# Will this change to a Trainium2 kernel pass its check?

The kernel runs 3 model parts in a row (pe, gru, lumina) on the 8 cores of one Trainium2 chip. It is written with Tile and Bass and kept as a source tree under src/, which a build step joins into one file. The check builds it, runs it in the instruction-level simulator with the race detector on, and compares the outputs with a reference. The source before the change passes.

## The change

~~~diff
--- a/src/gru/layer.py
+++ b/src/gru/layer.py
@@ -27,5 +27,5 @@
     steps.run(k, g, entry.spread, entry.last, between)
     tables.use(k, tables.ATTENTION)
     late = output.rows(k, g, 4, 2, 0, [(k.dve, g.mul_n[5])], sb.g_y1[:, 1])
-    return g, late, lambda: output.rows(k, g, 0, 4, 2, [(k.act, g.sig_z[5])], sb.g_y1[:, 0])
+    return g, late, lambda: output.rows(k, g, 0, 4, 3, [], sb.g_y1[:, 0])
 
--- a/src/gru/plan.py
+++ b/src/gru/plan.py
@@ -5,20 +5,20 @@
 ROWS = (
     ("g_w_in", W0, (P, 6, 2304), BF, "down", "gru"),
     ("g_w_back", W0 + 27648, (P, 6, 2304), BF, "down", "gru"),
-    ("g_w_o", W0 + 55296, (P, 6, 768), BF, "down", "gru_out"),
+    ("g_w_o", W0 + 55296, (P, 6, 768), BF, "down", "l_wo"),
     ("g_h", G0, (P, 2, 192), F32, "down", "gru"),
     ("g_hb", G0 + 1536, (P, 192), BF, "down", "gru"),
     ("g_hT", G0 + 1920, (P, 6, 7, 32), BF, "down", "gru_out"),
     ("g_xT", G0 + 4608, (P, 6, 6, 32), BF, "down", "gru_out"),
     ("g_b_in", G0 + 6912, (1, 2304), BF, "down", "gru"),
-    ("g_b_o", G0 + 11520, (1, 768), BF, "down", "gru_out"),
+    ("g_b_o", G0 + 11520, (1, 768), BF, "down", "l_wo"),
     ("g_r", A0 + 25856, (P, 192), F32, "gru", "gru"),
     ("g_z", A0 + 26624, (P, 192), F32, "gru", "gru"),
     ("g_xn", A0 + 34688, (P, 2, 192), F32, "gru", "gru"),
     ("g_u", A0 + 28160, (P, 192), F32, "gru", "gru"),
     ("g_t", A0 + 28928, (P, 192), F32, "gru", "gru"),
     ("g_n", A0 + 29696, (P, 192), F32, "gru", "gru"),
-    ("g_hC", A0 + 33536, (P, 6, 6, 16), BF, "gru", "gru_out"),
-    ("g_y1", A0 + 30464, (P, 2, 768), BF, "gru", "l_in"),
+    ("g_hC", A0 + 33536, (P, 6, 6, 16), BF, "gru", "l_wo"),
+    ("g_y1", A0 + 30464, (P, 2, 768), BF, "gru", "l_wo"),
 )
 
--- a/src/lumina/layer.py
+++ b/src/lumina/layer.py
@@ -14,8 +14,7 @@
         self.batch, self.mark = enter.load_angles(k), None
     def make(self, k):
         self.mark = enter.tables(k, self.batch)
-def heads(k, angles):
-    ones = enter.blank(k)
+def heads(k, angles, ones):
     warm(k, BANK_SPARE, 8)
     h = enter.spread(k, mod.gains(k))
     turns, v = project.run(k, h, angles, ones)
--- a/src/lumina/mlp.py
+++ b/src/lumina/mlp.py
@@ -23,7 +23,7 @@
         k.dve.after(k.act, silu[j])
         hid[j] = k.dve.mark(nc.vector.tensor_mul(sb.l_hid[:, j], sb.l_sg[:, j % 2], up))
     return hid
-def run(k, x2_mark, sent):
+def run(k, x2_mark):
     nc, sb = k.nc, k.sb
     hid = hidden(k)
     k.stream.wait(k.pe, "l_down")
@@ -35,7 +35,7 @@
         for j in range(HC):
             k.pe.after(k.dve, hid[j])
             inst = nc.tensor.matmul(ps, lhsT=sb.l_w_down[:, j, m * P : (m + 1) * P], rhs=sb.l_hid[:, j], start=(j == 0), stop=(j == HC - 1))
-        spreads.append(reduce.spread(k, m, ps, k.pe.mark(inst), sent))
+        spreads.append(reduce.spread(k, m, ps, k.pe.mark(inst)))
     reduce.exchange(k, "ff", spreads, "h2")
     ff, mark = reduce.total(k, "ff", BANK_SUM, [])
     gate = mod.vector(k, GATE_M, 0, KC).unsqueeze(2).broadcast_to([P, KC, OWN])
--- a/src/lumina/output.py
+++ b/src/lumina/output.py
@@ -18,7 +18,7 @@
             k.pe.after(*spreads[m - 4])
         nc.tensor.matmul(ps, lhsT=sb.l_w_o[:, 0, cols], rhs=sb.l_mix[:, 0], start=True, stop=False)
         mark = k.pe.mark(nc.tensor.matmul(ps, lhsT=sb.l_w_o[0:64, 1, cols], rhs=sb.l_mix[0:64, 1], start=False, stop=True))
-        spreads.append(reduce.spread(k, m, ps, mark, 0))
+        spreads.append(reduce.spread(k, m, ps, mark))
     reduce.exchange(k, "att", spreads, "nall")
 def finish(k, x_mark):
     nc, sb = k.nc, k.sb
--- a/src/lumina/plan.py
+++ b/src/lumina/plan.py
@@ -58,12 +58,10 @@
     ("l_y", V0 + 29696, (P, 12, 32), BF, "l_down", "end"),
     ("l_yn", V0 + 30464, (32, 1536), BF, "l_down", "end"),
 )
-HEADS_USE = (
-    "k_mats", "k_eps", "k_minus", "v_cols", "l_mod", "l_g1", "l_g2", "l_nall", "l_hT", "l_cosT", "l_sinT",
-    "l_sq", "l_rs", "l_ln", "l_qg", "l_t1", "l_t2", "l_qa", "l_ka", "l_va", "l_PT", "l_lnr", "l_rl", "l_m2", "l_mix", "l_send", "l_recv", "l_w_qkv",
-    "l_w_o", "l_w_gate", "l_w_up", "l_w_down",
+MIDDLE_USE = (
+    "k_mats", "k_eps", "pe_y0", "g_w_o", "g_hC", "g_b_o", "g_y1", "l_mod", "l_g2", "l_recv", "l_x2", "l_xT", "l_x2b", "l_c", "l_sq2", "l_rstd",
+    "l_h2", "l_h2all",
 )
-MIDDLE_USE = ("k_mats", "k_eps", "l_mod", "l_g2", "l_recv", "l_x2", "l_xT", "l_x2b", "l_c", "l_sq2", "l_rstd", "l_h2", "l_h2all")
 TAIL_USE = (
     "k_mats", "l_mod", "l_recv", "l_x2", "l_h2all", "l_w_gate", "l_w_up", "l_w_down", "l_sg", "l_hid", "l_send", "l_c2", "l_y", "l_yn",
 )
--- a/src/lumina/reduce.py
+++ b/src/lumina/reduce.py
@@ -1,14 +1,14 @@
 from src.lumina.config import KC, OWN
-def spread(k, m, ps, mark, free):
+def spread(k, m, ps, mark):
     dst, src = k.sb.l_send[:, :, m], ps.rearrange("p (s t) -> p s t", t=OWN)
     line, copy = ((k.act, k.nc.scalar.copy), (k.dve, k.nc.vector.tensor_copy))[m % 2]
     line.after(k.pe, mark)
-    k.x.departed(line, free)
+    k.x.departed(line, k.send_free)
     return line, line.mark(copy(dst, src))
 def exchange(k, key, spreads, behind):
     for line, mark in spreads[-2:]:
         k.pool.after(line, mark)
-    k.x.scatter(key, k.sb.l_recv[:, :, :], k.sb.l_send[:, :, :, :].rearrange("p s m t -> p s (m t)"), (k.pool, behind))
+    k.send_free = k.x.scatter(key, k.sb.l_recv[:, :, :], k.sb.l_send[:, :, :, :].rearrange("p s m t -> p s (m t)"), (k.pool, behind))
 def total(k, key, bank, free):
     ps = k.sb.bank(bank)[:, 0 : KC * OWN]
     k.x.arrived(k.pe, key)
--- a/src/main.py
+++ b/src/main.py
@@ -16,7 +16,7 @@
         self.pe, self.act, self.dve = Line(tc, nc.tensor, "pe"), Line(tc, nc.scalar, "act"), Line(tc, nc.vector, "dve")
         self.pool, self.sp = Line(tc, nc.gpsimd, "pool"), Line(tc, nc.sync, "sp")
         self.stream, self.x = Stream(tc, self.sp), Exchange(tc, nc)
-        self.up_done = {}
+        self.up_done, self.send_free = {}, 0
         self.sb = Arena(tc.nc, [*consts.ROWS, *vectors.ROWS, *pe_plan.ROWS, *gru_plan.ROWS, *lumina_plan.ROWS])
         consts.name_matrices(self.sb)
 def input_shard_spec():
--- a/src/pe/plan.py
+++ b/src/pe/plan.py
@@ -40,7 +40,7 @@
     ("pe_h2", A0 + 15360, (P, 8, 160), BF, "wo", "up"),
     ("pe_rstd", A0 + 17920, (P, 2, 160), F32, "wo", "wo"),
     ("pe_hid", A0 + 29184, (P, 32, 160), BF, "up", "down"),
-    ("pe_y0", A0 + 19200, (P, 8, 160), BF, "down", "gru_out"),
+    ("pe_y0", A0 + 19200, (P, 8, 160), BF, "down", "l_wo"),
     ("pe_y0n", A0 + 21760, (P, 2, 1024), BF, "down", "gru_out"),
 )
 
--- a/src/schedule.py
+++ b/src/schedule.py
@@ -18,26 +18,26 @@
         angles = lumina.Angles(k)
         g, late, early = gru.run(k, entry)
         x = enter.norm_and_send(k, g, late)
+        ones = enter.blank(k)
         wide, narrow = mlp.rows(k, y)
+        k.pe.after(k.dve, narrow)
+        angles.make(k)
         k.x.arrived(k.pool, "nall")
         y0.send(k, 0, 128, sb.pe_y0n[:, 0], (k.act, wide))
         y0.send(k, 128, 32, sb.pe_y0n[0:32, 1], (k.dve, narrow))
+        lumina.prefetch_late(k)
+        lumina.heads(k, angles.mark, ones)
+        y0.arrived(k, k.sp)
+    with passage(k, "middle", plan.MIDDLE_USE, (y1,)):
         y1.send(k, 64, 32, sb.g_y1[0:32, 1], (k.act, late))
         y1.send(k, 0, 64, sb.g_y1[0:64, 0], (k.act, early()))
-        angles.make(k)
-    with passage(k, "heads", plan.HEADS_USE, (y0, y1)):
-        lumina.prefetch_late(k)
-        lumina.heads(k, angles.mark)
+        x2 = lumina.middle(k, x)
         y1.arrived(k, k.sp)
-        y0.arrived(k, k.sp)
-    y1.store(k, k.outs[1], 6, 0)
-    with passage(k, "middle", plan.MIDDLE_USE):
-        x2 = lumina.middle(k, x)
-        sent = k.x.sent
         k.x.arrived(k.sp, "h2")
     y0.store(k, k.outs[0], 10, 0)
+    y1.store(k, k.outs[1], 6, 0)
     with passage(k, "tail", plan.TAIL_USE, (y2,)):
-        rows = mlp_of_lumina.run(k, x2, sent)
+        rows = mlp_of_lumina.run(k, x2)
         y2.send(k, 0, 32, sb.l_yn[:, :], *rows)
         k.x.departed(k.pool, k.x.sent)
         y2.arrived(k, k.sp)
~~~

## Review

The diff moves enter.blank(k) from src/lumina/layer.py into src/schedule.py, moves angles.make(k) up there and folds the heads passage into the section before it. No line has been printed yet. What stands in src/schedule.py before the change: which passage holds these calls, which tiles does it use, and in what order do the sends, stores and waits come?

~~~text
$ cat -n src/schedule.py | sed -n '1,60p'
1	from concourse import mybir
2	from src.common.results import Rows
3	from src.common.sections import passage, trunk
4	from src.gru import layer as gru
5	from src.lumina import enter, plan
6	from src.lumina import layer as lumina
7	from src.lumina import mlp as mlp_of_lumina
8	from src.pe import layer as pe
9	from src.pe import mlp
10	def run(k):
11	    with k.tc.manual_schedule(engines={mybir.EngineType.SP}):
12	        stages(k)
13	def stages(k):
14	    sb = k.sb
15	    y0, y1, y2 = Rows(k, "y0", 160, 1024), Rows(k, "y1", 96, 768), Rows(k, "y2", 32, 1536)
16	    with trunk(k, "trunk"):
17	        y, entry = pe.run(k)
18	        angles = lumina.Angles(k)
19	        g, late, early = gru.run(k, entry)
20	        x = enter.norm_and_send(k, g, late)
21	        wide, narrow = mlp.rows(k, y)
22	        k.x.arrived(k.pool, "nall")
23	        y0.send(k, 0, 128, sb.pe_y0n[:, 0], (k.act, wide))
24	        y0.send(k, 128, 32, sb.pe_y0n[0:32, 1], (k.dve, narrow))
25	        y1.send(k, 64, 32, sb.g_y1[0:32, 1], (k.act, late))
26	        y1.send(k, 0, 64, sb.g_y1[0:64, 0], (k.act, early()))
27	        angles.make(k)
28	    with passage(k, "heads", plan.HEADS_USE, (y0, y1)):
29	        lumina.prefetch_late(k)
30	        lumina.heads(k, angles.mark)
31	        y1.arrived(k, k.sp)
32	        y0.arrived(k, k.sp)
33	    y1.store(k, k.outs[1], 6, 0)
34	    with passage(k, "middle", plan.MIDDLE_USE):
35	        x2 = lumina.middle(k, x)
36	        sent = k.x.sent
37	        k.x.arrived(k.sp, "h2")
38	    y0.store(k, k.outs[0], 10, 0)
39	    with passage(k, "tail", plan.TAIL_USE, (y2,)):
40	        rows = mlp_of_lumina.run(k, x2, sent)
41	        y2.send(k, 0, 32, sb.l_yn[:, :], *rows)
42	        k.x.departed(k.pool, k.x.sent)
43	        y2.arrived(k, k.sp)
44	    y2.store(k, k.outs[2], 2, 0)
~~~

The lines show trunk, then a heads passage with plan.HEADS_USE, a middle and a tail; y0 and y1 arrive on SP at lines 31-32. The change moves enter.blank and angles.make, both tied to src/lumina/enter.py. What do blank, load_angles, tables and norm_and_send write, on which engines, and after which waits?

~~~text
$ cat -n src/lumina/enter.py | sed -n '1,80p'
1	from src.common import consts, norm, rope
2	from src.common.lines import Batch
3	from src.common.names import ALU, P
4	from src.lumina import load, mod
5	from src.lumina.config import EPS, KC, SHIFT_A, XC
6	BANK_X, BANK_N, BANK_ANGLES = 5, 6, 7
7	def turn(k, rows, mark, bank, out, copier):
8	    ps = k.sb.bank_bf(bank)[:, 0 : XC * 32]
9	    k.pe.after(*mark)
10	    for c in range(XC):
11	        inst = k.nc.tensor.transpose(ps[:, c * 32 : (c + 1) * 32], rows[:, c * P : (c + 1) * P], k.sb.k_ident[0:32, 0:32])
12	    copier.after(k.pe, k.pe.mark(inst))
13	    copy = k.nc.scalar.copy if copier is k.act else k.nc.vector.tensor_copy
14	    return copier.mark(copy(out.rearrange("p c t -> p (c t)"), ps))
15	def norm_and_send(k, g, rows_mark):
16	    nc, sb = k.nc, k.sb
17	    y = sb.g_y1[0:32, 1]
18	    k.dve.after(k.act, rows_mark)
19	    for i in range(2):
20	        inst = nc.vector.bn_stats(sb.v_st[0:32, 0, i], y[:, 384 * i : 384 * i + 384])
21	    k.dve.chain(inst)
22	    stats = k.dve.mark(nc.vector.bn_aggr(sb.v_mv[0:32, 0], sb.v_st[0:32, 0].rearrange("p a b -> p (a b)")))
23	    rs = sb.v_rs[0:32, 0:1]
24	    k.pool.after(k.dve, stats)
25	    k.pool.chain(nc.gpsimd.tensor_scalar_add(rs, sb.v_mv[0:32, 0, 1:2], EPS))
26	    root = k.pool.mark(consts.inverse_root(k, rs, 1, 32))
27	    k.dve.after(k.pool, root)
28	    k.dve.after(k.dve, stats)
29	    n = k.dve.mark(nc.vector.tensor_scalar(out=sb.l_n[0:32, :], in0=y, scalar1=sb.v_mv[0:32, 0, 0:1], scalar2=rs, op0=ALU.subtract, op1=ALU.mult))
30	    k.pe.after(k.act, g.heads[6])
31	    k.pe.after(k.dve, g.tails[6])
32	    x = turn(k, y, (k.act, rows_mark), BANK_X, sb.l_xT[:, :, :], k.act)
33	    k.pool.after(k.dve, turn(k, sb.l_n[0:32, :], (k.dve, n), BANK_N, sb.l_nT[:, :, :], k.dve))
34	    k.x.gather("nall", sb.l_nall[:, :, :, :].rearrange("p r c t -> p r (c t)"), sb.l_nT[:, :, :].rearrange("p c t -> p (c t)"), (k.pool, "mod"))
35	    return x
36	def load_angles(k):
37	    batch = Batch(k.tc, "l_angles")
38	    k.pool.after(k.pe, k.down_done)
39	    load.angles(k, batch)
40	    return batch
41	def tables(k, batch):
42	    sb = k.sb
43	    batch.done(k.pool)
44	    angles = rope.Tables(sb.l_angx, BANK_ANGLES)
45	    angles.add(k, [(sb.l_angn[:, i], out[:, :].rearrange("p (c s b) -> p s c b", s=2, b=16)) for i, out in enumerate((sb.l_cosT, sb.l_sinT))])
46	    return angles.copied
47	def blank(k):
48	    nc, sb = k.nc, k.sb
49	    nc.vector.memset(sb.l_qa[64:128, :, :], 0.0)
50	    nc.vector.memset(sb.l_ka[64:128, :, :], 1.0)
51	    return k.dve.mark(nc.vector.memset(sb.l_va[:, :, :, :], 1.0))
52	def spread(k, gains):
53	    sb, marks = k.sb, []
54	    k.act.after(k.dve, gains)
55	    k.dve.after(k.dve, gains)
56	    for line in (k.dve, k.act):
57	        k.x.arrived(line, "nall")
58	    for c in range(KC):
59	        dst = sb.l_hT[:, c].rearrange("p (r t) -> p r t", t=32)
60	        line = (k.dve, k.act)[c % 2]
61	        marks.append((line, norm.affine(k, line, dst, sb.l_nall[:, :, c % XC], sb.l_g1[:, c : c + 1], mod.vector(k, SHIFT_A, c))))
62	    return marks
~~~

The same diff gives longer lives to g_w_o, g_b_o, g_hC, g_y1 and pe_y0 and drops HEADS_USE in src/lumina/plan.py. Which offsets and lives do the lumina tiles have there, and which of them fall on the bytes of those longer-lived tiles?

~~~text
$ cat -n src/lumina/plan.py | sed -n '1,75p'
1	from src.common.names import BF, F32, P
2	from src.pe.plan import A0
3	W0 = 68608
4	V0 = 4096
5	L0, L1 = A0, A0 + 29184 + 18048
6	ROWS = (
7	    ("l_w_qkv", W0, (P, 12, 576), BF, "down", "l_qkv"),
8	    ("l_w_o", W0 + 13824, (P, 2, 1536), BF, "down", "l_wo"),
9	    ("l_w_mod0", A0 + 29184, (P, 12, 640), BF, "wo", "wo"),
10	    ("l_w_mod3", A0 + 44544, (P, 12, 128), BF, "wo", "wo"),
11	    ("l_w_mod1", 4096, (P, 12, 256), BF, "att", "wo"),
12	    ("l_w_mod2", A0 + 20736, (P, 12, 128), BF, "wo", "wo"),
13	    ("l_w_gate", W0 + 47616, (P, 12, 512), BF, "gru", "l_ff"),
14	    ("l_w_up", W0 + 59904, (P, 12, 512), BF, "gru", "l_ff"),
15	    ("l_w_down", W0 + 72192, (P, 4, 1536), BF, "gru", "l_down"),
16	    ("l_silu", 3264, (P, 12), BF, "start", "wo"),
17	    ("l_modown", 3296, (P, 9), F32, "start", "gru"),
18	    ("l_mod", 3360, (P, 8, 9), F32, "start", "end"),
19	    ("l_g1", 3648, (P, 12), F32, "start", "end"),
20	    ("l_g2", 3712, (P, 12), F32, "start", "end"),
21	    ("l_th", 3776, (P, 12), F32, "start", "gru"),
22	    ("l_c0", 3872, (P, 12), F32, "start", "gru"),
23	    ("l_n", L0, (P, 768), BF, "l_in", "l_in"),
24	    ("l_nT", L0 + 1536, (P, 6, 32), BF, "l_in", "l_in"),
25	    ("l_nall", L0 + 7680, (P, 8, 6, 32), BF, "up", "l_in"),
26	    ("l_xT", L1, (P, 6, 32), BF, "l_in", "l_wo"),
27	    ("l_angx", W0 + 84480, (P, 8, 2, 32, 2), BF, "gru", "l_in"),
28	    ("l_angn", W0 + 86528, (P, 2, 2, 32), BF, "gru", "l_in"),
29	    ("l_cosT", W0 + 86784, (P, 256), BF, "gru", "l_qkv"),
30	    ("l_sinT", W0 + 87296, (P, 256), BF, "gru", "l_qkv"),
31	    ("l_recv", V0, (P, 8, 384), BF, "l_in", "l_down"),
32	    ("l_h2all", V0 + 6144, (P, 8, 12, 32), BF, "l_in", "l_ff"),
33	    ("l_hT", V0 + 12288, (P, 12, 256), BF, "l_in", "l_qkv"),
34	    ("l_sq", V0 + 18432, (P, 3, 256), BF, "l_qkv", "l_qkv"),
35	    ("l_rs", V0 + 19968, (P, 3, 256), F32, "l_qkv", "l_qkv"),
36	    ("l_ln", V0 + 23040, (P, 3, 256), F32, "l_qkv", "l_qkv"),
37	    ("l_qg", V0 + 26112, (P, 3, 256), BF, "l_qkv", "l_qkv"),
38	    ("l_t1", V0 + 27648, (P, 3, 256), BF, "l_qkv", "l_qkv"),
39	    ("l_t2", V0 + 29184, (P, 3, 256), BF, "l_qkv", "l_qkv"),
40	    ("l_qa", V0 + 30720, (P, 3, 256), BF, "l_in", "l_att"),
41	    ("l_ka", V0 + 32256, (P, 3, 256), BF, "l_in", "l_att"),
42	    ("l_va", V0 + 33792, (P, 2, 3, 128), BF, "l_in", "l_att"),
43	    ("l_PT", V0 + 35328, (P, 3, 2, 256), BF, "l_att", "l_att"),
44	    ("l_lnr", V0 + 38400, (P, 2, 256), F32, "l_att", "l_att"),
45	    ("l_rl", V0 + 40448, (P, 2, 256), F32, "l_att", "l_att"),
46	    ("l_m2", V0 + 42496, (P, 6), BF, "l_att", "l_att"),
47	    ("l_mix", V0 + 42528, (P, 2, 256), BF, "l_att", "l_wo"),
48	    ("l_send", V0 + 43552, (P, 8, 12, 32), BF, "l_wo", "l_down"),
49	    ("l_x2", V0 + 18432, (P, 12, 32), F32, "l_wo", "l_down"),
50	    ("l_x2b", V0 + 19968, (P, 12, 32), BF, "l_wo", "l_wo"),
51	    ("l_c", V0 + 20736, (P, 12, 32), F32, "l_wo", "l_wo"),
52	    ("l_sq2", V0 + 22272, (P, 12, 32), BF, "l_wo", "l_wo"),
53	    ("l_rstd", V0 + 23040, (P, 2, 32), F32, "l_wo", "l_wo"),
54	    ("l_h2", V0 + 23296, (P, 12, 32), BF, "l_wo", "l_wo"),
55	    ("l_hid", V0 + 24064, (P, 4, 256), BF, "l_ff", "l_down"),
56	    ("l_sg", V0 + 26112, (P, 2, 256), F32, "l_ff", "l_ff"),
57	    ("l_c2", V0 + 28160, (P, 12, 32), F32, "l_down", "l_down"),
58	    ("l_y", V0 + 29696, (P, 12, 32), BF, "l_down", "end"),
59	    ("l_yn", V0 + 30464, (32, 1536), BF, "l_down", "end"),
60	)
61	HEADS_USE = (
62	    "k_mats", "k_eps", "k_minus", "v_cols", "l_mod", "l_g1", "l_g2", "l_nall", "l_hT", "l_cosT", "l_sinT",
63	    "l_sq", "l_rs", "l_ln", "l_qg", "l_t1", "l_t2", "l_qa", "l_ka", "l_va", "l_PT", "l_lnr", "l_rl", "l_m2", "l_mix", "l_send", "l_recv", "l_w_qkv",
64	    "l_w_o", "l_w_gate", "l_w_up", "l_w_down",
65	)
66	MIDDLE_USE = ("k_mats", "k_eps", "l_mod", "l_g2", "l_recv", "l_x2", "l_xT", "l_x2b", "l_c", "l_sq2", "l_rstd", "l_h2", "l_h2all")
67	TAIL_USE = (
68	    "k_mats", "l_mod", "l_recv", "l_x2", "l_h2all", "l_w_gate", "l_w_up", "l_w_down", "l_sg", "l_hid", "l_send", "l_c2", "l_y", "l_yn",
69	)
~~~

The lines of src/lumina/enter.py show Pool waiting for the l_angles batch in tables and blank writing l_qa, l_ka and l_va on DVE; src/lumina/plan.py puts l_w_gate at W0+47616 from gru and l_xT at L1. The diff's src/gru/plan.py hunk places g_w_o and others with W0, G0 and A0: what are those values, and which rows and functions of the diff stand where?

~~~text
$ grep -rnE '^(W0|G0|A0|V0|L0)\b.*=|"gru_out"|"l_angles"|STAGES|STEPS|def (prefetch_late|middle|rows|scatter|gather|departed|arrived|copied|passage|trunk|send|copy)\b|import .*\b(A0|W0)\b' src
src/pe/norm.py:16:def rows(k, s, t):
src/pe/mlp.py:50:def rows(k, y):
src/pe/plan.py:43:    ("pe_y0", A0 + 19200, (P, 8, 160), BF, "down", "gru_out"),
src/pe/plan.py:44:    ("pe_y0n", A0 + 21760, (P, 2, 1024), BF, "down", "gru_out"),
src/gru/config.py:1:STEPS, SEQ, UNITS = 6, 16, 768
src/gru/output.py:3:def rows(k, g, first, steps, bank, free, out):
src/gru/state.py:2:from src.gru.config import EACH, FIRST_BLOCK, KC, SEQ, STEPS
src/gru/state.py:6:    src = sb.pe_y0[:, c, SEQ * FIRST_BLOCK : SEQ * (FIRST_BLOCK + STEPS)].rearrange("p (s b) -> p s b", b=SEQ)
src/gru/state.py:9:    return k.dve.mark(k.nc.vector.tensor_copy(dst, src.unsqueeze(2).broadcast_to([P, STEPS, 2, SEQ])))
src/gru/plan.py:2:from src.pe.plan import A0
src/gru/plan.py:3:W0 = 4096
src/gru/plan.py:4:G0 = A0 + 29184 + 10240
src/gru/plan.py:8:    ("g_w_o", W0 + 55296, (P, 6, 768), BF, "down", "gru_out"),
src/gru/plan.py:11:    ("g_hT", G0 + 1920, (P, 6, 7, 32), BF, "down", "gru_out"),
src/gru/plan.py:12:    ("g_xT", G0 + 4608, (P, 6, 6, 32), BF, "down", "gru_out"),
src/gru/plan.py:14:    ("g_b_o", G0 + 11520, (1, 768), BF, "down", "gru_out"),
src/gru/plan.py:21:    ("g_hC", A0 + 33536, (P, 6, 6, 16), BF, "gru", "gru_out"),
src/gru/steps.py:4:from src.gru.config import EACH, GROUPS, KC, STEPS
src/gru/steps.py:84:    for s in range(STEPS):
src/gru/steps.py:86:        if s + 1 < STEPS:
src/gru/steps.py:94:        if s + 1 < STEPS:
src/common/arena.py:4:STAGES = ("start", "qkv", "att", "wo", "up", "down", "gru", "gru_out", "l_in", "l_qkv", "l_att", "l_wo", "l_ff", "l_down", "end")
src/common/arena.py:14:    stage = STAGES.index
src/common/sections.py:2:def trunk(k, name):
src/common/sections.py:5:def passage(k, name, uses, rows=()):
src/common/results.py:8:    def send(self, k, at, n, src, *ready):
src/common/results.py:14:    def arrived(self, k, line):
src/common/exchange.py:6:    def send(self, key, dst, src, behind=None, **pattern):
src/common/exchange.py:14:    def gather(self, key, dst, src, behind=None):
src/common/exchange.py:16:    def scatter(self, key, dst, src, behind=None):
src/common/exchange.py:18:    def arrived(self, line, key):
src/common/exchange.py:23:    def departed(self, line, sent):
src/lumina/layer.py:8:def prefetch_late(k):
src/lumina/layer.py:23:def middle(k, x):
src/lumina/plan.py:2:from src.pe.plan import A0
src/lumina/plan.py:3:W0 = 68608
src/lumina/plan.py:4:V0 = 4096
src/lumina/plan.py:5:L0, L1 = A0, A0 + 29184 + 18048
src/lumina/mod.py:31:def send(k, mark, past):
src/lumina/enter.py:37:    batch = Batch(k.tc, "l_angles")
(41 lines in all)
~~~

The lines show W0 is 4096 for src/gru/plan.py and 68608 for src/lumina/plan.py, and G0 is A0+39424; A0 itself was not shown. The diff now sets k.send_free from the result of k.x.scatter. In src/common/exchange.py, what does scatter give back, which semaphore does departed wait on, and which sends raise it?

~~~text
$ cat -n src/common/exchange.py | sed -n '1,60p'
1	class Exchange:
2	    def __init__(self, tc, nc):
3	        self.tc, self.nc = tc, nc
4	        self.left, self.sent = tc.alloc_semaphore("exchange_left"), 0
5	        self.came = {}
6	    def send(self, key, dst, src, behind=None, **pattern):
7	        if behind:
8	            self.arrived(*behind)
9	        sem = self.tc.alloc_semaphore(f"came_{key}")
10	        self.nc.gpsimd.remote_dma_broadcast_einops(dst, src, sem, self.left, **pattern)
11	        self.sent += self.nc.gpsimd.remote_dma_broadcast_local_sem_inc
12	        self.came[key] = (sem, 16)
13	        return self.sent
14	    def gather(self, key, dst, src, behind=None):
15	        return self.send(key, dst, src, behind, repeat="R p f -> S p R f")
16	    def scatter(self, key, dst, src, behind=None):
17	        return self.send(key, dst, src, behind, rearrange="R p S f -> S p R f")
18	    def arrived(self, line, key):
19	        sem, value = self.came[key]
20	        if line.seen.get(key, 0) < value:
21	            line.e.wait_ge(sem, value)
22	            line.seen[key] = value
23	    def departed(self, line, sent):
24	        if line.seen.get("left", 0) < sent:
25	            line.e.wait_ge(self.left, sent)
26	            line.seen["left"] = sent
~~~

src/common/exchange.py returns the running total from every send, and departed waits on the one exchange_left semaphore that every send raises, so a wait for the att total can now come while h2 raises it. How do the libraries order the increments of one semaphore by several remote broadcasts, and when do they report a semaphore race?

~~~text
$ grep -rnE '[Ss]emaphore race|semaphore.*(race|ambig|order)|local_sem|remote_dma_broadcast|race detector|(increments?|inc) .*(order|race|meet)' docs
(library or docs, not printed)
~~~

The docs pointed to docs/trainium-docs/memories/02-psum.md:206, where two engines' accesses to the same 32-partition quadrant of one PSUM bank without an order are reported as a conflict; how shared counts are judged was not shown, so that stays open for exchange_left. enter.tables uses bank 7, and the diff's heads now follows it in the same trunk section with warm(k, BANK_SPARE, 8). In src/lumina/layer.py, which bank is BANK_SPARE, and what stands in heads, prefetch_late and middle?

~~~text
$ cat -n src/lumina/layer.py | sed -n '1,50p'
1	from src.common import tables
2	from src.common.warm import warm
3	from src.lumina import attention, enter, load, mlp, mod, output, project
4	BANK_SPARE = 7
5	def prefetch_early(k):
6	    for key, out, in_ in load.projection_weights(k):
7	        k.stream.push(key, out, in_, [(k.pe, k.up_done[7])])
8	def prefetch_late(k):
9	    k.x.arrived(k.sp, "nall")
10	    for key, out, in_ in load.mlp_weights(k):
11	        k.stream.push(key, out, in_, [(k.pe, k.down_done)])
12	class Angles:
13	    def __init__(self, k):
14	        self.batch, self.mark = enter.load_angles(k), None
15	    def make(self, k):
16	        self.mark = enter.tables(k, self.batch)
17	def heads(k, angles):
18	    ones = enter.blank(k)
19	    warm(k, BANK_SPARE, 8)
20	    h = enter.spread(k, mod.gains(k))
21	    turns, v = project.run(k, h, angles, ones)
22	    return output.partials(k, attention.run(k, turns, v))
23	def middle(k, x):
24	    x2 = output.finish(k, x)
25	    tables.use(k, tables.SILU)
26	    return x2
~~~

BANK_SPARE is 7, the bank that enter.tables fills, and heads calls warm on it with no wait of its own; the old passage boundary stood between the two. Line 16 of src/lumina/layer.py goes to enter.tables and so to rope.Tables. In src/common/rope.py, which engine writes bank 7, which engine reads it out, and does PE wait for that reader?

~~~text
$ cat -n src/common/rope.py | sed -n '1,45p'
1	from src.common.names import ALU, P
2	class Tables:
3	    def __init__(self, wide, bank):
4	        self.wide, self.bank, self.turned, self.copied = wide, bank, 0, 0
5	    def add(self, k, jobs):
6	        nc, sb = k.nc, k.sb
7	        k.pool.after(k.pe, self.turned)
8	        for i, (angles, _) in enumerate(jobs):
9	            n = angles.shape[1]
10	            for h in range(2):
11	                src = angles.unsqueeze(3).broadcast_to([P, n, 32, 2])
12	                spread = k.pool.mark(nc.gpsimd.tensor_copy(self.wide[:, 4 * i : 4 * i + n, h], src))
13	        k.pe.after(k.pool, spread)
14	        k.pe.after(k.act, self.copied)
15	        ps = sb.bank_bf(self.bank)
16	        for i, (angles, _) in enumerate(jobs):
17	            for t in range(angles.shape[1]):
18	                src = self.wide[:, 4 * i + t].rearrange("p h i two -> p (h i two)")
19	                inst = nc.tensor.transpose(ps[:, (4 * i + t) * P : (4 * i + t + 1) * P], src, sb.k_ident[:, :])
20	        self.turned = k.pe.mark(inst)
21	        k.act.after(k.pe, self.turned)
22	        for i, (angles, out) in enumerate(jobs):
23	            cols = ps[:, 4 * i * P : (4 * i + angles.shape[1]) * P]
24	            self.copied = k.act.mark(nc.scalar.copy(out, cols.rearrange("p (t c b) -> p t c b", c=8, b=16)))
25	class Turn:
26	    turned = sin = done = None
27	def rotate(k, raw, raw_mark, n, cos, sin, bank, bank_free, t1, t2, outs):
28	    nc, sb, r = k.nc, k.sb, Turn()
29	    ps = sb.bank(bank)[:, 0:n]
30	    k.pe.after(*raw_mark)
31	    k.pe.after(*bank_free)
32	    r.turned = k.pe.mark(nc.tensor.matmul(ps, lhsT=sb.k_turn[:, :], rhs=raw, start=True, stop=True))
33	    k.dve.after(*raw_mark)
34	    nc.vector.tensor_mul(t1, raw, cos)
35	    k.dve.after(k.pe, r.turned)
36	    r.sin = k.dve.chain(nc.vector.tensor_mul(t2, ps, sin))
37	    for rows, dst in outs:
38	        inst = nc.vector.tensor_tensor(out=dst, in0=t1[rows], in1=t2[rows], op=ALU.add)
39	    r.done = k.dve.mark(inst)
40	    return r
~~~

ACT reads bank 7 at lines 22-24 of src/common/rope.py after PE's transposes, and of ACT's marks add gives PE an earlier copied mark to wait for, not the new one. heads calls warm from src.common.warm on that same bank. What does warm write to its bank and after which waits, and where are the copied or angles marks awaited?

~~~text
$ grep -rnE 'def warm|warm\(|BANK_SPARE|\.copied|angles\b.*(after|run)|after\(k\.act, angles|tile_critical|critical\(|k\.ones|nc\.tensor\.matmul\(.*bank\(|def passage|def trunk|BANK_[A-Z]+.*=' src
src/pe/first.py:16:    angles = rope.Tables(sb.pe_angx, project.BANK_SPARE)
src/pe/first.py:26:            k.pe.after(k.act, angles.copied)
src/pe/first.py:27:            norm.turn(k, n, t - 2, (0, 1), project.BANK_SPARE, IDLE.get(t, 0))
src/pe/first.py:37:            project.turn(k, p, i, CHUNKS[i], angles.copied)
src/pe/first.py:41:            marks[i] = project.products(k, p, i, CHUNKS[i], [(k.act, n.copied[t - 2]), (k.dve, scaled)])
src/pe/first.py:45:    k.norms, p.last, p.angles = n, marks[2][2], angles.copied
src/pe/norm.py:7:        self.stats, self.roots, self.rows, self.turned, self.copied = {}, {}, {}, {}, {}
src/pe/norm.py:33:    warm(k, spare, idle)
src/pe/norm.py:35:    k.pe.after(k.act, s.copied.get(t - 2))
src/pe/norm.py:42:    s.copied[t] = k.act.mark(nc.scalar.copy(dst, ps.rearrange("p k (c b) -> p k c b", b=16)))
src/pe/layer.py:39:    k.cols = vectors.turn(k, loads.late, project.BANK_SPARE)
src/pe/layer.py:42:    warm(k, 5, 12)
src/pe/layer.py:53:            warm(k, 6, 4)
src/pe/layer.py:56:            warm(k, 6, 4)
src/pe/project.py:4:BANK_Q, BANK_K, BANKS_TURN, BANK_V, BANK_SPARE = 2, 3, (4, 5), 6, 7
src/pe/project.py:75:    ps = sb.bank(BANK_V)[:, 0:n].rearrange("p (t f) -> p t f", f=P)
src/gru/state.py:3:BANK_A, BANK_B = 5, 6
src/gru/steps.py:5:BANKS_A, BANKS_B, BANK_SPARE = (0, 1), (2, 3), 7
src/gru/steps.py:9:        self.sig_z, self.mul_n, self.copied, self.turned, self.heads, self.tails = {}, {}, {}, {}, {}, {}
src/gru/steps.py:37:    g.copied[s] = k.act.mark(k.nc.scalar.copy(sb.g_xn[:, s % 2], sb.bank(BANKS_B[s % 2])[:, EACH : 2 * EACH]))
src/gru/steps.py:43:    k.pe.after(k.act, g.copied[s])
src/gru/steps.py:89:            warm(k, BANK_SPARE, 9)
src/common/warm.py:1:def warm(k, bank, count):
src/common/warm.py:4:        k.nc.tensor.matmul(k.sb.bank(bank), lhsT=k.sb.k_ident[:, :], rhs=rhs, start=True, stop=True)
src/common/sections.py:2:def trunk(k, name):
src/common/sections.py:3:    return k.tc.tile_critical(name=name)
src/common/sections.py:5:def passage(k, name, uses, rows=()):
src/common/sections.py:10:    with k.tc.tile_critical(name=name, done=done):
src/common/rope.py:4:        self.wide, self.bank, self.turned, self.copied = wide, bank, 0, 0
src/common/rope.py:14:        k.pe.after(k.act, self.copied)
src/common/rope.py:24:            self.copied = k.act.mark(nc.scalar.copy(out, cols.rearrange("p (t c b) -> p t c b", c=8, b=16)))
src/lumina/output.py:6:BANKS, BANK_SUM, BANKS_NORM, BANK_SPARE = (0, 1, 2, 6), 7, (3, 4), 5
src/lumina/output.py:25:    warm(k, BANK_SPARE, 20)
src/lumina/output.py:37:        sb.k_eps[:, 1:2], BANKS_NORM, sb.l_h2[:, :, :], sb.l_g2[:, :], mod.vector(k, SHIFT_M, 0, KC), lambda i: warm(k, BANK_SPARE, (3, 5)[i]),
src/lumina/output.py:41:    warm(k, BANK_SPARE, 16)
src/lumina/layer.py:4:BANK_SPARE = 7
src/lumina/layer.py:19:    warm(k, BANK_SPARE, 8)
src/lumina/mlp.py:4:BANKS_GATE, BANKS_UP, BANKS_DOWN, BANK_SUM, BANKS_ROWS = (0, 2), (1, 6), (3, 4, 5, 7), 0, (1, 2)
src/lumina/mod.py:25:        inst = nc.tensor.matmul(sb.bank(BANK)[:, j : j + 1], lhsT=w[:, c, at * P : (at + 1) * P], rhs=sb.l_silu[:, c : c + 1], start=(c == 0), stop=(c == KC - 1))
src/lumina/enter.py:6:BANK_X, BANK_N, BANK_ANGLES = 5, 6, 7
(44 lines in all)
~~~

Line 4 of src/common/warm.py is a start=True matmul into the bank it is given; no line of the list makes PE wait for angles between src/lumina/layer.py:17 and :19. Lines 1 and 4 of warm alone were shown. Does warm carry any wait of its own, which rhs does it stream, and how much of the bank does it write?

~~~text
$ cat -n src/common/warm.py | sed -n '1,12p'
1	def warm(k, bank, count):
2	    rhs = k.sb.k_mats[:, :, :].rearrange("p a b -> p (a b)")
3	    for _ in range(count):
4	        k.nc.tensor.matmul(k.sb.bank(bank), lhsT=k.sb.k_ident[:, :], rhs=rhs, start=True, stop=True)
~~~

warm has no wait: it writes sb.bank(bank) on PE straight away, with k_mats as rhs. The order before the change can then have come from the passage boundary alone, as src/common/sections.py opens one for trunk and passage. What does a passage list as its uses, and what does its entry wait for?

~~~text
$ cat -n src/common/sections.py | sed -n '1,40p'
1	from contextlib import contextmanager
2	def trunk(k, name):
3	    return k.tc.tile_critical(name=name)
4	@contextmanager
5	def passage(k, name, uses, rows=()):
6	    fin = k.tc.alloc_semaphore(f"fin_{name}")
7	    lines = (k.pe, k.act, k.dve, k.pool, k.sp)
8	    done = {(fin, len(lines)): k.sb.whole(uses)}
9	    done |= {(r.got, 1): [r.buf[:, :, :]] for r in rows}
10	    with k.tc.tile_critical(name=name, done=done):
11	        yield
12	        for line in lines:
13	            line.after(line, line.n)
14	            line.e.nop().then_inc(fin, 1)
~~~

Lines 3, 8 and 10-14 of src/common/sections.py show that a passage is its own tile_critical section with the uses as what it completes, while trunk names none; folding heads into trunk thus removes the boundary before warm. The other open point on banks is the diff's early call with bank 3 and an empty free list. In src/gru/output.py, which banks does rows write, and after which waits?

~~~text
$ cat -n src/gru/output.py | sed -n '1,40p'
1	from src.common.names import P
2	from src.gru.config import FIRST_BLOCK, KC, SEQ, UNITS
3	def rows(k, g, first, steps, bank, free, out):
4	    nc, sb = k.nc, k.sb
5	    n, x0 = steps * SEQ, SEQ * (FIRST_BLOCK + first)
6	    ps = sb.bank(bank, 2)[0:n]
7	    for line, mark in free:
8	        k.pe.after(line, mark)
9	    k.pe.after(k.dve, g.compact[first + steps - 1])
10	    for i in range(8):
11	        k.stream.wait(k.pe, f"g_w_o{i}")
12	    for at, width in ((0, 512), (512, 256)):
13	        cols = slice(at, at + width)
14	        for c in range(KC):
15	            lhs = sb.g_hC[:, c, first : first + steps].rearrange("p s b -> p (s b)")
16	            nc.tensor.matmul(ps[:, cols], lhsT=lhs, rhs=sb.g_w_o[:, c, cols], start=(c == 0), stop=False)
17	        for c in range(at // P, (at + width) // P):
18	            nc.tensor.matmul(ps[:, c * P : (c + 1) * P], lhsT=sb.pe_y0[:, c, x0 : x0 + n], rhs=sb.k_ident[:, :], start=False, stop=False)
19	        inst = nc.tensor.matmul(ps[:, cols], lhsT=sb.k_ones[0:1, 0:n], rhs=sb.g_b_o[:, cols], start=False, stop=True)
20	    k.act.after(k.pe, k.pe.mark(inst))
21	    return k.act.mark(nc.scalar.copy(out[0:n], ps[:, 0:UNITS]))
~~~

Lines 6 and 20-21 of src/gru/output.py show rows taking two banks from bank 3 and ACT reading them after PE's mark; src/lumina/output.py:6 has BANKS_NORM (3, 4), whose waits were not read. Bank 7 is decided: ACT copies at src/common/rope.py:24, PE's warm at src/lumina/layer.py:19 waits for nothing. Which result does the check give for the changed kernel?

## Verdict

1. The change puts angles.make and lumina.heads into one trunk section, moves early and the y1 sends to middle, and lets the ff spreads wait for the att total instead of the later one.
2. Bank 7: src/lumina/enter.py:6 and 44 give it to rope.Tables. PE transposes into it (src/common/rope.py:19), and ACT copies it out to l_cosT and l_sinT (lines 22-24).
3. Before, the passage at src/schedule.py:28 opened a new tile_critical section (src/common/sections.py:10) between that copy and heads.
4. Now heads follows in the same section. Its PE work begins with warm(k, BANK_SPARE, 8), BANK_SPARE = 7 (src/lumina/layer.py:4, 19). src/common/warm.py:1-4 has matmuls and no wait. prefetch_late waits on SP, and the two y0 sends lie between; no printed line between angles.make and warm has PE wait for the new copied mark. PE can overwrite bank 7 while ACT reads it. This fires and weighs most.
5. Memory: g_w_o now ends at 4096+55296+9216 = 68608, where lumina's W0 begins; l_send ends at 4096+43552+6144 = 53792, below g_w_o's 59392. g_hC, g_y1, pe_y0 and g_b_o miss l_n, l_nT, l_nall and l_xT by their A0 offsets.
6. Open: a wait for the att total on exchange_left, which h2 also raises (src/common/exchange.py:10-11, 25); and banks 3-4 between early and BANKS_NORM. Both come after bank 7's conflict.

Forecast: data race.

## The check

~~~text
tile_stack_pe_gru_lumina.py: 44 modules, 1727 lines
E   concourse.bass_interp.WorkerRaceCondition: Worker process crashed during simulation: 4 (exit code 1)
E   Worker 4 raised bass_rust.PsumBankConflict: PSUM bank conflict (core 3): Activation READ(psum_banks) and the earlier PE WRITE(psum_banks) both use PSUM bank 7, partitions 0-31, and nothing orders them: the earlier instruction is PE instruction #1946 and engine Activation is only synchronized with PE instructions through #1945. Two engines may not access one 2048-byte PSUM bank within the same 32-partition quadrant at the same time, reads included and whether or not their bytes overlap (here partitions 0-127 on PE and 0-127 on Activation): the bank is one single-ported RAM per partition and the hardware does not arbitrate. On trn2 the NEFF runs to completion and NRT reports TRAINIUM_NC_ERROR_TYPE_PSUM_COLLISION (NRT_EXEC_COMPLETED_WITH_ERR, code 1004), a colliding read can return corrupted data and a colliding Activation or DVE write is mostly dropped; measured for every pairing of a PE write, an Activation read or write and a DVE read or write in one block, clean across quadrants and across banks. Order the two with a semaphore wait, or put them on different banks. (neuron-cc's s
E   Prior Instruction I-3499 :  PE Matmult out=[dt.float32@psum_banks_set+3584:[[4096, 128], [1, 512]]] in=[dt.bfloat16@timed_kernel/k_mats_101_set:[[512, 128], [1, 512]], dt.bfloat16@timed_kernel/k_mats_101_set:[[512, 128], [1, 128]]] start_tensor_calc=True stop_tensor_calc=True tile_size=(128, 128) tile_position=(0, 0)  layer=timed_kernel
E   Current Instruction I-3484 : ACT TensorCopy wait:S[line_pe]>=294 out=[dt.bfloat16@timed_kernel/l_cosT_194_set:[[256, 128], [16, 2], [32, 8], [1, 16]]] in=[dt.bfloat16@psum_banks_set+7168:[[8192, 128], [1, 256]]]  update:S[line_act]++1 layer=timed_kernel
E   Prior WRITE AP: PhysicalAccessPattern(ap=[[4096, 128], [1, 512]], offset=3584, dtype=dt.float32, dynamic_ap_info=None, memref='psum_banks', memsetref='psum_banks_set', shape_register=None, bass_ap=None)
E   Current READ AP: PhysicalAccessPattern(ap=[[8192, 128], [1, 256]], offset=7168, dtype=dt.bfloat16, dynamic_ap_info=None, memref='psum_banks', memsetref='psum_banks_set', shape_register=None, bass_ap=None)
E   Prior Instruction Traceback:
E     File "test_sim_stack_pe_gru_lumina.py", line 1161, in test_tile_stack_pe_gru_lumina
E       _rtest()
E     File "test_sim_stack_pe_gru_lumina.py", line 867, in test_tile_stack_pe_gru_lumina
E       _ret = tile_stack_pe_gru_lumina_kernel(tc, ins, outs)
E     File "src/main.py:35, in tile_stack_pe_gru_lumina_kernel
E       schedule__run(k)
E     File "src/schedule.py:12, in schedule__run
E       schedule__stages(k)
E     File "src/schedule.py:29, in schedule__stages
E       lumina_layer__heads(k, angles.mark, ones)
E     File "src/lumina/layer.py:18, in lumina_layer__heads
E       common_warm__warm(k, lumina_layer__BANK_SPARE, 8)
E     File "src/common/warm.py:4, in common_warm__warm
E       k.nc.tensor.matmul(k.sb.bank(bank), lhsT=k.sb.k_ident[:, :], rhs=rhs, start=True, stop=True)
E   Current Instruction Traceback:
E     File "test_sim_stack_pe_gru_lumina.py", line 1161, in test_tile_stack_pe_gru_lumina
E       _rtest()
E     File "test_sim_stack_pe_gru_lumina.py", line 867, in test_tile_stack_pe_gru_lumina
E       _ret = tile_stack_pe_gru_lumina_kernel(tc, ins, outs)
E     File "src/main.py:35, in tile_stack_pe_gru_lumina_kernel
E       schedule__run(k)
E     File "src/schedule.py:12, in schedule__run
E       schedule__stages(k)
E     File "src/schedule.py:24, in schedule__stages
E       angles.make(k)
E     File "src/lumina/layer.py:16, in make
E       self.mark = lumina_enter__tables(k, self.batch)
E     File "src/lumina/enter.py:45, in lumina_enter__tables
E       angles.add(k, [(sb.l_angn[:, i], out[:, :].rearrange("p (c s b) -> p s c b", s=2, b=16)) for i, out in enumerate((sb.l_cosT, sb.l_sinT))])
E     File "src/common/rope.py:24, in add
E       self.copied = k.act.mark(nc.scalar.copy(out, cols.rearrange("p (t c b) -> p t c b", c=8, b=16)))
1 failed
~~~

## Finding the cause

The check answered data race: PE's warm at src/common/warm.py:4 and ACT's copy at src/common/rope.py:24 meet in bank 7, as the message says. Banks 3-4 were left open, shared by early and BANKS_NORM of src/lumina/output.py:6. In that file, what stands ahead of the writes to banks 3-4 in finish, and does anything make PE wait for ACT's copy there?

~~~text
$ cat -n src/lumina/output.py | sed -n '1,50p'
1	from src.common import norm
2	from src.common.names import ALU, P
3	from src.common.warm import warm
4	from src.lumina import mod, reduce
5	from src.lumina.config import GATE_A, KC, OWN, SHIFT_M, TOKENS, WIDTH, XC
6	BANKS, BANK_SUM, BANKS_NORM, BANK_SPARE = (0, 1, 2, 6), 7, (3, 4), 5
7	def partials(k, mixed):
8	    nc, sb = k.nc, k.sb
9	    spreads = []
10	    for h in range(3):
11	        k.pe.after(k.dve, mixed[h])
12	    for i in range(2):
13	        k.stream.wait(k.pe, f"l_w_o{i}")
14	    for m in range(KC):
15	        ps = sb.bank(BANKS[m % 4])[:, 0:TOKENS]
16	        cols = slice(m * P, (m + 1) * P)
17	        if m >= 4:
18	            k.pe.after(*spreads[m - 4])
19	        nc.tensor.matmul(ps, lhsT=sb.l_w_o[:, 0, cols], rhs=sb.l_mix[:, 0], start=True, stop=False)
20	        mark = k.pe.mark(nc.tensor.matmul(ps, lhsT=sb.l_w_o[0:64, 1, cols], rhs=sb.l_mix[0:64, 1], start=False, stop=True))
21	        spreads.append(reduce.spread(k, m, ps, mark))
22	    reduce.exchange(k, "att", spreads, "nall")
23	def finish(k, x_mark):
24	    nc, sb = k.nc, k.sb
25	    warm(k, BANK_SPARE, 20)
26	    att, mark = reduce.total(k, "att", BANK_SUM, [])
27	    gate = mod.vector(k, GATE_A, 0, KC).unsqueeze(2).broadcast_to([P, KC, OWN])
28	    k.dve.after(k.pe, mark)
29	    k.dve.chain(nc.vector.tensor_mul(sb.l_x2[:, :, :], att, gate))
30	    twice = sb.l_xT[:, :, :].rearrange("p c t -> p (c t)").unsqueeze(1).broadcast_to([P, 2, XC * OWN])
31	    x2 = sb.l_x2[:, :, :].rearrange("p (two c) t -> p two (c t)", two=2)
32	    k.dve.after(k.act, x_mark)
33	    k.dve.mark(nc.vector.tensor_tensor(out=sb.l_x2b[:, :, :].rearrange("p (two c) t -> p two (c t)", two=2), in0=x2, in1=twice, op=ALU.add))
34	    x2_mark = k.dve.mark(nc.vector.tensor_tensor(out=x2, in0=x2, in1=twice, op=ALU.add))
35	    h2 = norm.short_norm(
36	        k, x2_mark, sb.l_x2[:, :, :], sb.l_x2b[:, :, :], sb.l_c[:, :, :], sb.l_sq2[:, :, :], sb.l_rstd[:, 1], sb.l_rstd[:, 0], KC, OWN, WIDTH,
37	        sb.k_eps[:, 1:2], BANKS_NORM, sb.l_h2[:, :, :], sb.l_g2[:, :], mod.vector(k, SHIFT_M, 0, KC), lambda i: warm(k, BANK_SPARE, (3, 5)[i]),
38	    )
39	    k.pool.after(k.dve, h2)
40	    k.x.gather("h2", sb.l_h2all[:, :, :, :].rearrange("p r c t -> p r (c t)"), sb.l_h2[:, :, :].rearrange("p c t -> p (c t)"), (k.pool, "att"))
41	    warm(k, BANK_SPARE, 16)
42	    return x2_mark
~~~

finish passes BANKS_NORM into norm.short_norm after DVE's x2_mark; its own lines show no wait of PE for ACT's copy of early, so banks 3-4 stay undecided. Lines 1 and 35-38 of src/lumina/output.py lead to short_norm. In src/common/norm.py, which PE writes take the two banks, and after which marks?

~~~text
$ grep -rnE 'def |after\(|mark\(|chain\(|matmul|bank' src/common/norm.py
2:def affine(k, line, out, x, scale, shift):
4:        return line.mark(k.nc.scalar.activation(out=out, in_=x, func=ACT.Identity, scale=scale, bias=shift))
5:    return line.mark(k.nc.vector.tensor_scalar(out=out, in0=x, scalar1=scale, scalar2=shift, op0=ALU.mult, op1=ALU.add))
6:def sums(k, parts, bank, n):
7:    ps = k.sb.bank(bank)[:, 0:n]
9:        k.pe.after(line, mark)
10:        inst = k.nc.tensor.matmul(ps, lhsT=k.sb.k_ones[:, :], rhs=part, start=(i == 0), stop=(i == len(parts) - 1))
11:    return k.pe.mark(inst)
12:def root(k, bank, n, mark, width, eps, ln, rstd):
14:    k.act.after(k.pe, mark)
15:    m = k.act.mark(nc.scalar.activation(out=ln, in_=k.sb.bank(bank)[:, 0:n], func=ACT.Ln, scale=1.0 / width, bias=eps))
16:    k.act.after(k.act, m)
17:    m = k.act.mark(nc.scalar.activation(out=rstd, in_=ln, func=ACT.Exp, scale=-0.5))
19:def feature_norm(k, x, x_mark, parts, c, sq, ln, rstd, chunks, n, width, eps, banks, out, gain, bias, idle=None):
21:    total = sums(k, parts, banks[0], n)
22:    mean = sb.bank(banks[0])[:, 0:n].unsqueeze(1).broadcast_to([P, chunks, n])
23:    k.dve.after(k.pe, total)
24:    k.dve.after(k.dve, x_mark)
25:    centred = k.dve.mark(nc.vector.scalar_tensor_tensor(out=c, in0=mean, scalar=-1.0 / width, in1=x, op0=ALU.mult, op1=ALU.add))
28:    k.act.after(k.dve, centred)
32:        m = k.act.mark(nc.scalar.activation(out=sq[:, a:b], in_=c[:, a:b], func=ACT.Square))
34:    total = sums(k, squares, banks[1], n)
37:    m = root(k, banks[1], n, total, width, eps, ln, rstd)
38:    k.dve.after(k.act, m)
39:    k.dve.after(k.dve, centred)
40:    m = k.dve.chain(nc.vector.tensor_mul(c, c, rstd.unsqueeze(1).broadcast_to([P, chunks, n])))
41:    k.act.after(k.dve, m)
44:def short_norm(k, x_mark, x, xb, c, sq, ln, rstd, chunks, n, width, eps, banks, out, gain, bias, idle):
48:    total = sums(k, [(xb[:, i], k.dve, x_mark - 1) for i in range(chunks)], banks[0], n)
50:    k.dve.after(k.pe, total)
51:    k.dve.after(k.dve, x_mark)
52:    centred = k.dve.chain(nc.vector.scalar_tensor_tensor(out=c, in0=row(sb.bank(banks[0])[:, 0:n]), scalar=-1.0 / width, in1=x, op0=ALU.mult, op1=ALU.add))
53:    k.act.after(k.dve, centred)
54:    squared = k.act.mark(nc.scalar.activation(out=sq, in_=c, func=ACT.Square))
55:    total = sums(k, [(sq[:, i], k.act, squared) for i in range(chunks)], banks[1], n)
57:    m = root(k, banks[1], n, total, width, eps, ln, rstd)
58:    k.dve.after(k.act, squared)
59:    k.dve.chain(nc.vector.tensor_mul(c, c, wide(gain)))
60:    k.dve.after(k.act, m)
61:    k.dve.chain(nc.vector.tensor_mul(c, c, row(rstd)))
(41 lines in all)
~~~

In src/common/norm.py sums writes banks[0], which is bank 3, after x_mark - 1 of DVE at line 48, and no wait for ACT comes before it; bank 4 follows ACT's squared mark. What decides bank 3 is whether the att total on DVE's path has an ACT wait. In src/lumina/reduce.py, which marks does total await?

~~~text
$ cat -n src/lumina/reduce.py | sed -n '1,30p'
1	from src.lumina.config import KC, OWN
2	def spread(k, m, ps, mark):
3	    dst, src = k.sb.l_send[:, :, m], ps.rearrange("p (s t) -> p s t", t=OWN)
4	    line, copy = ((k.act, k.nc.scalar.copy), (k.dve, k.nc.vector.tensor_copy))[m % 2]
5	    line.after(k.pe, mark)
6	    k.x.departed(line, k.send_free)
7	    return line, line.mark(copy(dst, src))
8	def exchange(k, key, spreads, behind):
9	    for line, mark in spreads[-2:]:
10	        k.pool.after(line, mark)
11	    k.send_free = k.x.scatter(key, k.sb.l_recv[:, :, :], k.sb.l_send[:, :, :, :].rearrange("p s m t -> p s (m t)"), (k.pool, behind))
12	def total(k, key, bank, free):
13	    ps = k.sb.bank(bank)[:, 0 : KC * OWN]
14	    k.x.arrived(k.pe, key)
15	    for line, mark in free:
16	        k.pe.after(line, mark)
17	    for r in range(8):
18	        inst = k.nc.tensor.matmul(ps, lhsT=k.sb.k_ident[:, :], rhs=k.sb.l_recv[:, r], start=(r == 0), stop=(r == 7))
19	    return ps.rearrange("p (m t) -> p m t", t=OWN), k.pe.mark(inst)
~~~

total in src/lumina/reduce.py awaits the att arrival and its free list, which finish gives as empty, so the lines printed show no wait for early's ACT copy on PE's way to bank 3. The line methods after, chain and mark were used unread. In src/common/lines.py, what do these methods wait on, and do they carry more than the named mark?

~~~text
$ grep -rnE . src/common/lines.py
1:class Line:
2:    def __init__(self, tc, engine, name):
3:        self.e, self.name = engine, name
4:        self.sem = tc.alloc_semaphore(f"line_{name}")
5:        self.n = 0
6:        self.seen = {}
7:    def mark(self, inst):
8:        inst.then_inc(self.sem, 1)
9:        self.n += 1
10:        return self.n
11:    def chain(self, inst):
12:        value = self.mark(inst)
13:        self.after(self, value)
14:        return value
15:    def after(self, line, value):
16:        if value and self.seen.get(line.name, 0) < value:
17:            self.e.wait_ge(line.sem, value)
18:            self.seen[line.name] = value
19:class Batch:
20:    def __init__(self, tc, name):
21:        self.name, self.sem, self.n = name, tc.alloc_semaphore(f"batch_{name}"), 0
22:    def load(self, engine, out, in_):
23:        engine.dma_start(out=out, in_=in_).then_inc(self.sem, 16)
24:        self.n += 16
25:        return self
26:    def done(self, line):
27:        if line.seen.get(self.name, 0) < self.n:
28:            line.e.wait_ge(self.sem, self.n)
29:            line.seen[self.name] = self.n
~~~

Line.after waits only for the named mark, and no printed line makes PE wait for early's ACT copy before short_norm first writes bank 3, so bank 3 likely meets a second conflict. Separately the exchange_left wait for the att total was open in the trace. In lib, which source raises SemaphoreRace, and under which condition on increments and waits?

~~~text
$ grep -rnE 'SemaphoreRace|[Ss]emaphore race|semaphore_race|remote_dma_broadcast_local_sem_inc' lib/concourse
(library or docs, not printed)
~~~

The hits in lib/concourse/race_detector.pyi name SemaphoreRace at line 42, while integration.py:427 waits for a full total; the condition itself was not shown. What does lib/concourse/race_detector.pyi say of increments, orders and waits?

~~~text
$ grep -rnE . lib/concourse/race_detector.pyi
(library or docs, not printed)
~~~

The condition behind SemaphoreRace was not shown, so exchange_left stays open. heads already receives the ACT mark of the last bank 7 copy as angles, from src/schedule.py. Does a PE wait on that mark, ahead of warm, remove the conflict in bank 7?

The message names PSUM bank 7 on core 3: ACT's copy to l_cosT (src/common/rope.py:24) and PE's matmul of warm (src/common/warm.py:4), with nothing ordering them. enter.tables has PE transpose the angles into BANK_ANGLES = 7, and ACT waits only for those transposes (line_pe at 294) before it copies. The change calls lumina.heads in the same trunk section as angles.make and drops the heads passage, whose boundary stood between them. PE therefore goes from the transposes straight to warm(k, BANK_SPARE, 8), BANK_SPARE = 7, and writes the bank while ACT's two copies can still be reading it. The line that set it off is lumina.heads(k, angles.mark, ones) inside trunk in src/schedule.py.

~~~diff
--- a/src/lumina/layer.py
+++ b/src/lumina/layer.py
@@ -15,6 +15,7 @@
     def make(self, k):
         self.mark = enter.tables(k, self.batch)
 def heads(k, angles, ones):
+    k.pe.after(k.act, angles)
     warm(k, BANK_SPARE, 8)
     h = enter.spread(k, mod.gains(k))
     turns, v = project.run(k, h, angles, ones)
~~~

The bank 7 conflict between ACT's copy and warm goes away, and the wait closes no cycle, since ACT's copy needs only the earlier transposes. The kernel may still fail: in middle, bank 3 has early's ACT copy and short_norm's PE sums with no order read between them.

~~~text
tile_stack_pe_gru_lumina.py: 44 modules, 1728 lines
E   concourse.bass_interp.WorkerRaceCondition: Worker process crashed during simulation: 1 (exit code 1), 2 (exit code 1), 3 (exit code 1)
E   Worker 1 raised bass_rust.PsumBankConflict: PSUM bank conflict (core 0): PE WRITE(psum_banks) and the earlier Activation READ(psum_banks) both use PSUM bank 3, partitions 0-31, and nothing orders them: the earlier instruction is Activation instruction #227 and engine PE is only synchronized with Activation instructions through #226. Two engines may not access one 2048-byte PSUM bank within the same 32-partition quadrant at the same time, reads included and whether or not their bytes overlap (here partitions 0-63 on Activation and 0-127 on PE): the bank is one single-ported RAM per partition and the hardware does not arbitrate. On trn2 the NEFF runs to completion and NRT reports TRAINIUM_NC_ERROR_TYPE_PSUM_COLLISION (NRT_EXEC_COMPLETED_WITH_ERR, code 1004), a colliding read can return corrupted data and a colliding Activation or DVE write is mostly dropped; measured for every pairing of a PE write, an Activation read or write and a DVE read or write in one block, clean across quadrants and across banks. Order the two with a semaphore wait, or put them on different banks. (neuron-c
E   Prior Instruction I-3842 : ACT TensorCopy wait:S[line_pe]>=333 out=[dt.bfloat16@timed_kernel/g_y1_171_set:[[1536, 64], [1, 768]]] in=[dt.float32@psum_banks_set+1536:[[4096, 64], [1, 768]]]  update:S[line_act]++1 layer=timed_kernel
E   Current Instruction I-3880 :  PE Matmult wait:S[line_dve]>=227 out=[dt.float32@psum_banks_set+1536:[[4096, 128], [1, 32]]] in=[dt.bfloat16@timed_kernel/l_x2b_215_set:[[384, 128], [1, 32]], dt.bfloat16@timed_kernel/k_mats_101_set+384:[[512, 128], [1, 128]]] start_tensor_calc=True stop_tensor_calc=False tile_size=(128, 128) tile_position=(0, 0)  layer=timed_kernel
E   Prior READ AP: PhysicalAccessPattern(ap=[[4096, 64], [1, 768]], offset=1536, dtype=dt.float32, dynamic_ap_info=None, memref='psum_banks', memsetref='psum_banks_set', shape_register=None, bass_ap=None)
E   Current WRITE AP: PhysicalAccessPattern(ap=[[4096, 128], [1, 32]], offset=1536, dtype=dt.float32, dynamic_ap_info=None, memref='psum_banks', memsetref='psum_banks_set', shape_register=None, bass_ap=None)
E   Prior Instruction Traceback:
E     File "test_sim_stack_pe_gru_lumina.py", line 1161, in test_tile_stack_pe_gru_lumina
E       _rtest()
E     File "test_sim_stack_pe_gru_lumina.py", line 867, in test_tile_stack_pe_gru_lumina
E       _ret = tile_stack_pe_gru_lumina_kernel(tc, ins, outs)
E     File "src/main.py:35, in tile_stack_pe_gru_lumina_kernel
E       schedule__run(k)
E     File "src/schedule.py:12, in schedule__run
E       schedule__stages(k)
E     File "src/schedule.py:33, in schedule__stages
E       y1.send(k, 0, 64, sb.g_y1[0:64, 0], (k.act, early()))
E     File "src/gru/layer.py:30, in <lambda>
E       return g, late, lambda: gru_output__rows(k, g, 0, 4, 3, [], sb.g_y1[:, 0])
E     File "src/gru/output.py:21, in gru_output__rows
E       return k.act.mark(nc.scalar.copy(out[0:n], ps[:, 0:gru_config__UNITS]))
E   Current Instruction Traceback:
E     File "test_sim_stack_pe_gru_lumina.py", line 1161, in test_tile_stack_pe_gru_lumina
E       _rtest()
E     File "test_sim_stack_pe_gru_lumina.py", line 867, in test_tile_stack_pe_gru_lumina
E       _ret = tile_stack_pe_gru_lumina_kernel(tc, ins, outs)
E     File "src/main.py:35, in tile_stack_pe_gru_lumina_kernel
E       schedule__run(k)
E     File "src/schedule.py:12, in schedule__run
E       schedule__stages(k)
E     File "src/schedule.py:34, in schedule__stages
E       x2 = lumina_layer__middle(k, x)
E     File "src/lumina/layer.py:24, in lumina_layer__middle
E       x2 = lumina_output__finish(k, x)
E     File "src/lumina/output.py:35, in lumina_output__finish
E       h2 = common_norm__short_norm(
E     File "src/common/norm.py:48, in common_norm__short_norm
E       total = common_norm__sums(k, [(xb[:, i], k.dve, x_mark - 1) for i in range(chunks)], banks[0], n)
E     File "src/common/norm.py:10, in common_norm__sums
E       inst = k.nc.tensor.matmul(ps, lhsT=k.sb.k_ones[:, :], rhs=part, start=(i == 0), stop=(i == len(parts) - 1))
E   (The other workers' errors are in this exception's `raised`, and on stderr.)
1 failed
~~~

The bank 7 conflict no longer stops the run, and bank 3 now does, as the message names ACT's copy of early against PE's sum. Printed lines of finish use banks 5, 7, 3 and 4, which leaves, among others, banks 1 and 2, used by partials before. docs/trainium-docs/programming-models/02-tile.md:135 came up on section entry and exit. Does that order partials' copies out of banks 1 and 2 ahead of middle?

~~~text
$ cat -n docs/trainium-docs/programming-models/02-tile.md | sed -n '126,165p'
(library or docs, not printed)
~~~

By the Tile page, all engines of a section with done=, as middle is, are held at its start until an earlier draining section is through, and trunk, which has no done, drains; so partials' copies from banks 1 and 2 are finished before middle. Does giving early those two banks instead of 3 and 4 clear the conflict, and does the exchange_left wait then hold?

The message names PSUM bank 3 on core 0: PE's write in sums (src/common/norm.py:10, from short_norm at line 48) and the earlier ACT read at src/gru/output.py:21. The changed src/gru/layer.py:30 gives early bank 3, and rows takes two banks from there, 3 and 4; src/lumina/output.py:6 has BANKS_NORM = (3, 4). The change also moved early from trunk into middle, ahead of finish, so no section boundary lies between them. PE waits for DVE's x_mark - 1 alone; the path behind it, the att arrival and l_recv total, has no wait for ACT's copy. ACT's instruction #227 is thus unordered with PE's write. The lines that set it off are the bank argument 3 and the move of early().

~~~diff
--- a/src/gru/layer.py
+++ b/src/gru/layer.py
@@ -27,5 +27,5 @@
     steps.run(k, g, entry.spread, entry.last, between)
     tables.use(k, tables.ATTENTION)
     late = output.rows(k, g, 4, 2, 0, [(k.dve, g.mul_n[5])], sb.g_y1[:, 1])
-    return g, late, lambda: output.rows(k, g, 0, 4, 3, [], sb.g_y1[:, 0])
+    return g, late, lambda: output.rows(k, g, 0, 4, 1, [], sb.g_y1[:, 0])
 
~~~

The conflict in bank 3 goes away, because finish uses banks 5, 7, 3 and 4 and the section entry orders the earlier use of banks 1 and 2. The kernel likely passes; the open risk is a semaphore race on exchange_left in the tail.

~~~text
tile_stack_pe_gru_lumina.py: 44 modules, 1728 lines
E   concourse.bass_interp.WorkerRaceCondition: Worker process crashed during simulation: 1 (exit code 1), 2 (exit code 1), 3 (exit code 1), 4 (exit code 1), 5 (exit code 1), 6 (exit code 1), 7 (exit code 1), 8 (exit code 1)
E   Worker 1 raised bass_rust.SemaphoreRace: Activation (I-4118) waits for semaphore $112 exchange_left >= 128, which can be met by Pool (I-3448) (incremented it to 80), Pool (I-3488) (incremented it to 96), Pool (I-3490) (incremented it to 112), Pool (I-3813) (incremented it to 128) and also by Pool (I-3813) (incremented it to 128), Pool (I-3820) (incremented it to 144), Pool (I-3844) (incremented it to 160), Pool (I-3932) (incremented it to 176): on hardware the wait may pass after either.
E   (The other workers' errors are in this exception's `raised`, and on stderr.)
1 failed
~~~

Bank 3 no longer stops the run, but the exchange_left wait does not hold: the message shows it met at 128 by two sets of increments, as later sends raise it to 144, 160 and 176. The repair depends on which sends come before the ff spreads. Where in src are departed, sent, send_free and exchange_left used?

~~~text
$ grep -rnE 'departed|\.sent\b|send_free|exchange_left|x\.(send|gather|scatter)\(|\.left\b|reduce\.|y[012]\.send' src
src/main.py:19:        self.up_done, self.send_free = {}, 0
src/pe/layer.py:62:        k.x.departed(line, k.x.sent)
src/pe/attention.py:60:        k.x.scatter(f"mix{j}", sb.pe_mixall[:, :, own : own + each], sb.pe_mix[:, :, own : own + each])
src/schedule.py:26:        y0.send(k, 0, 128, sb.pe_y0n[:, 0], (k.act, wide))
src/schedule.py:27:        y0.send(k, 128, 32, sb.pe_y0n[0:32, 1], (k.dve, narrow))
src/schedule.py:32:        y1.send(k, 64, 32, sb.g_y1[0:32, 1], (k.act, late))
src/schedule.py:33:        y1.send(k, 0, 64, sb.g_y1[0:64, 0], (k.act, early()))
src/schedule.py:41:        y2.send(k, 0, 32, sb.l_yn[:, :], *rows)
src/schedule.py:42:        k.x.departed(k.pool, k.x.sent)
src/common/results.py:12:        k.x.send(key, self.buf[:, at : at + n, :], src, repeat="R p f -> S R p f")
src/common/exchange.py:4:        self.left, self.sent = tc.alloc_semaphore("exchange_left"), 0
src/common/exchange.py:10:        self.nc.gpsimd.remote_dma_broadcast_einops(dst, src, sem, self.left, **pattern)
src/common/exchange.py:11:        self.sent += self.nc.gpsimd.remote_dma_broadcast_local_sem_inc
src/common/exchange.py:13:        return self.sent
src/common/exchange.py:23:    def departed(self, line, sent):
src/common/exchange.py:25:            line.e.wait_ge(self.left, sent)
src/lumina/reduce.py:6:    k.x.departed(line, k.send_free)
src/lumina/reduce.py:11:    k.send_free = k.x.scatter(key, k.sb.l_recv[:, :, :], k.sb.l_send[:, :, :, :].rearrange("p s m t -> p s (m t)"), (k.pool, behind))
src/lumina/output.py:21:        spreads.append(reduce.spread(k, m, ps, mark))
src/lumina/output.py:22:    reduce.exchange(k, "att", spreads, "nall")
src/lumina/output.py:26:    att, mark = reduce.total(k, "att", BANK_SUM, [])
src/lumina/output.py:40:    k.x.gather("h2", sb.l_h2all[:, :, :, :].rearrange("p r c t -> p r (c t)"), sb.l_h2[:, :, :].rearrange("p c t -> p (c t)"), (k.pool, "att"))
src/lumina/mlp.py:38:        spreads.append(reduce.spread(k, m, ps, k.pe.mark(inst)))
src/lumina/mlp.py:39:    reduce.exchange(k, "ff", spreads, "h2")
src/lumina/mlp.py:40:    ff, mark = reduce.total(k, "ff", BANK_SUM, [])
src/lumina/mod.py:37:    k.x.gather("mod", sb.l_mod[:, :, :], sb.l_modown[:, :])
src/lumina/enter.py:34:    k.x.gather("nall", sb.l_nall[:, :, :, :].rearrange("p r c t -> p r (c t)"), sb.l_nT[:, :, :].rearrange("p c t -> p (c t)"), (k.pool, "mod"))
~~~

The list shows three callers of departed (src/pe/layer.py:62, src/schedule.py:42, src/lumina/reduce.py:6), with src/schedule.py:26-33, the h2 gather at src/lumina/output.py:40 and att at line 22 all issued before the tail, and ff at src/lumina/mlp.py:39 after its spreads. Does waiting for the total of all those sends, once l_send has been sent, remove the ambiguity and let the check pass?

The message is a SemaphoreRace: ACT waits for exchange_left >= 128 in the tail. Pool's att send brings the count to 128; the y1 sends and h2 raise it to 144, 160 and 176, and the message's second set reaches the count with these three and att's own send. The wait is src/lumina/reduce.py:6, where the change replaced the total taken after middle (sent = k.x.sent) by k.send_free, the att total that line 11 takes from scatter. src/common/exchange.py:10-11 gives every send the one semaphore, so the att total does not tell att's send from the three issued after it. By the ff spreads k.x.sent is 176, and ff's own send follows the marks of both copying engines, so nothing later can meet that wait.

~~~diff
--- a/src/lumina/reduce.py
+++ b/src/lumina/reduce.py
@@ -3,7 +3,7 @@
     dst, src = k.sb.l_send[:, :, m], ps.rearrange("p (s t) -> p s t", t=OWN)
     line, copy = ((k.act, k.nc.scalar.copy), (k.dve, k.nc.vector.tensor_copy))[m % 2]
     line.after(k.pe, mark)
-    k.x.departed(line, k.send_free)
+    k.x.departed(line, k.send_free and k.x.sent)
     return line, line.mark(copy(dst, src))
 def exchange(k, key, spreads, behind):
     for line, mark in spreads[-2:]:
~~~

The semaphore race goes away: the att spreads still skip the wait, since send_free is 0 there, and the ff spreads wait for 176, which all sends must have raised. The check likely passes, as the run had already reached the tail.

~~~text
tile_stack_pe_gru_lumina.py: 44 modules, 1728 lines
Relative error of output 0 in the simulator: 2.944e-03
Relative error of output 1 in the simulator: 3.911e-03
Relative error of output 2 in the simulator: 4.379e-03
1 passed
~~~

The fix was run again with one part left out at a time (lines of the changed kernel):
- src/gru/layer.py:30: needed; without it: E   concourse.bass_interp.WorkerRaceCondition: Worker process crashed during simulation: 1 (exit code 1), 4 (exit code 1), 5 (exit code 1), 6 (exit code 1), 7 (exit code 1), 8 (exit code 1)
- src/lumina/layer.py:18: needed; without it: E   concourse.bass_interp.WorkerRaceCondition: Worker process crashed during simulation: 4 (exit code 1)
- src/lumina/reduce.py:6: needed; without it: E   concourse.bass_interp.WorkerRaceCondition: Worker process crashed during simulation: 1 (exit code 1), 2 (exit code 1), 3 (exit code 1), 4 (exit code 1), 5 (exit code 1), 6 (exit code 1), 7 (exit c

## Why

With heads folded into trunk, PE's warm (src/common/warm.py:4) and ACT's copy to l_cosT (src/common/rope.py:24) meet unordered in PSUM bank 7 (first run). Once PE waited for angles, the second run named bank 3: early's ACT copy against short_norm's PE write. With early on banks 1 and 2, the third reported a SemaphoreRace: two sets of increments, one with those of y1 and h2, can meet ACT's wait for exchange_left at 128. The full fix passed, and failed with any one part left out.

The second try slipped in leaving that wait at att's total; later sends raise the count to 176.

Here a PE write and an ACT read in one bank failed unordered, while a section boundary, a wait or separate banks held; the tail's exchange_left wait failed at att's total and held at the total of sends issued so far.

Read before the verdict: src/schedule.py:1-60, src/lumina/enter.py:1-80, src/lumina/plan.py:1-75, src/common/exchange.py:1-60, src/lumina/layer.py:1-50, src/common/rope.py:1-45, src/common/warm.py:1-12, src/common/sections.py:1-40, src/gru/output.py:1-40.
